# Will this change to a Trainium2 kernel pass its check?

The kernel runs 3 model parts in a row (whispe, codegen350, persimmon) on the 8 cores of one Trainium2 chip. It is written with Tile and Bass and kept as a source tree under src/, which a build step joins into one file. The check builds it, runs it in the instruction-level simulator with the race detector on, and compares the outputs with a reference. The source before the change passes.

## The change

~~~diff
--- a/src/codegen350/loads.py
+++ b/src/codegen350/loads.py
@@ -1,5 +1,5 @@
 from src.common.stream import by_chunk, chunked, gated
-BEHIND = {8: "r_mix0"}
+BEHIND = {8: "r_h1"}
 def loads(K):
     m, w = K.mem, lambda n: K.ins["codegen350_" + n]
     wu, wd = by_chunk(w("w_up")), w("w_down").rearrange("(k p) n -> p k n", p=128)
--- a/src/codegen350/order.py
+++ b/src/codegen350/order.py
@@ -15,14 +15,17 @@
     heads(K, 0)
     K.pool.wait_ge(*quadnorm.arrived(K, 4))
     before.deal(K, 2)
+    for k in (2, 3):
+        fuse.chunk(K, k)
     heads(K, 1)
     before_out.send(K, 0)
     before_out.send(K, 1)
-    for k in (2, 3):
+    for k in (4, 5):
         fuse.upper(K, k)
     ffn.up(K, 1, 0)
     ffn.gelu(K, 1, 0)
-    fuse.upper(K, 4)
+    for k in (6, 7):
+        fuse.upper(K, k)
     K.pe.wait_ge(S.rr, 4)
     K.pe.wait_ge(S.ev, 6)
     K.pe.wait_ge(S.hs, 5)
@@ -33,7 +36,7 @@
     K.act.preload_act_table_set("exp_and_others")
     K.pe.wait_ge(S.ve, 2)
     scores.maxima_row(K, HEADS, 3, 1, on_dve=True)
-    for k in (2, 3, 4):
+    for k in (4, 5, 6, 7):
         fuse.lower(K, k)
     ffn.hidden(K, 1, 0, 0)
     qkv.wait_heads(K)
@@ -56,8 +59,6 @@
             ffn.down(K, 1, n, T)
         ffn.deal(K, 1, n)
     scores.score_half(K, HEADS, 4, 0, 1, banks=(5, 6))
-    for k in (5, 6):
-        fuse.chunk(K, k)
     scores.maxima_row(K, HEADS, 4, 0, on_dve=True)
     softmax.piece(K, HEADS, 4, 0, 0)
     softmax.piece(K, HEADS, 4, 0, 1)
@@ -68,7 +69,6 @@
     softmax.values(K, HEADS, 4, 0, 0)
     softmax.values(K, HEADS, 4, 0, 1)
     ffn.mixed(K, 0)
-    fuse.chunk(K, 7)
     ffn.hidden(K, 0, 0, 0)
     ffn.hidden(K, 0, 0, 1)
     out.add(K, 1)
--- a/src/persimmon/config.py
+++ b/src/persimmon/config.py
@@ -3,9 +3,10 @@
 NAME = "persimmon_"
 CHUNKS, TILES, PIECES = 8, 8, 4
 DOWN = (2, 3, 4, 5, 6, 7, 0, 1)
+WD = [(k, n) for n in range(2) for k in (2, 4, 6)] + [(2, 2), (4, 2), (0, 0), (0, 1), (6, 2), (0, 2), (2, 3), (4, 3), (6, 3), (0, 3)]
 BLOCK = 5
 TILE0 = 20
-LOADS = [*(f"wu{c + 8 * f}" for c in range(8) for f in range(2)), *(f"wd{k}{n}" for n in range(4) for k in DOWN[::2]), "bd"]
+LOADS = [*(f"wu{c + 8 * f}" for c in range(8) for f in range(2)), *(f"wd{k}{n}" for k, n in WD), "bd"]
 def load(name):
     return len(FIRST) + len(SECOND) + LOADS.index(name)
 
--- a/src/persimmon/loads.py
+++ b/src/persimmon/loads.py
@@ -1,7 +1,7 @@
 from src.common.kit import quarter, row
 from src.common.stream import gated
-from src.persimmon.config import DOWN
-BEHIND = {0: "r_h0", 5: "r_h4", 17: "r_h5"}
+from src.persimmon.config import WD
+BEHIND = {8: "r_h3", 12: "r_h4", 24: "r_h5"}
 def loads(K):
     S, m, w = K.sem, K.mem, lambda n: K.ins["persimmon_" + n]
     wu = w("w_up").rearrange("(f j p u) n -> p (f j) u n", f=2, j=4, u=2)
@@ -9,10 +9,7 @@
     gates = {0: [(S.fu, 8)], 2: [(S.q, 9), (S.tab, 1)], 4: [(S.q, 9)], 6: [(S.zp, 3)]}
     out = [
         *[(m.wu3[:, c], wu[:, c // 2, c % 2]) for low in range(8) for c in (low, low + 8)],
-        *[
-            (m.wd3[:, k : k + 2, quarter(n, 512)], wd[:, k : k + 2, quarter(n, 512)], *gates[k])
-            for n in range(4) for k in DOWN[::2]
-        ],
+        *[(m.wd3[:, k : k + 2, quarter(n, 512)], wd[:, k : k + 2, quarter(n, 512)], *gates[k]) for k, n in WD],
         (m.bd3[:], row(w("b_down")), (S.dn, 12)),
     ]
     return gated(K, out, BEHIND)
--- a/src/whispe/order.py
+++ b/src/whispe/order.py
@@ -91,33 +91,28 @@
     for step, *what in steps:
         step(*what)
 def blocks(K):
+    oproj.turn(K, 1)
     K.pe.wait_ge(K.sem.tq4, 2)
-    consts.warm(K, 10, 0)
-    oproj.turn(K, 1)
     consts.warm(K, 5, 0)
     oproj.project(K, 1)
-    consts.warm(K, 14, 0)
+    oproj.turn(K, 2)
+    consts.warm(K, 5, 0)
+    oproj.project(K, 2)
+    quadnorm.combine(K, 1)
+    oproj.finish(K, 1)
     for m in range(4):
         ffn.up(K, 0, m)
         if m == 0:
-            quadnorm.combine(K, 1)
-            oproj.finish(K, 1)
+            quadnorm.combine(K, 2)
+            oproj.finish(K, 2)
+            quadnorm.turn(K, 1, 1)
         if m == 2:
-            quadnorm.turn(K, 1, 1)
-            oproj.turn(K, 2)
-        if m == 3:
-            oproj.project(K, 2)
+            quadnorm.turn(K, 2, 2)
     ffn.down_first(K, 0)
-    quadnorm.combine(K, 2)
-    oproj.finish(K, 2)
     pieces(K, 0)
     deal(K, 0)
     for m in range(4):
         ffn.up(K, 1, m)
-        if m == 0:
-            quadnorm.turn(K, 2, 2)
-        if m % 2:
-            fuse.chunk(K, m // 2)
     tables.widen(K)
     ffn.down_first(K, 1)
     pieces(K, 1)
@@ -134,6 +129,8 @@
             tables.turn(K)
         if m == 2:
             quadnorm.turn(K, 3, 0)
+        if m % 2:
+            fuse.chunk(K, m // 2)
     ffn.down_first(K, 2)
     out.add(K, 1)
     next_norm.read(K, 1)
~~~

## Review

The change moves fuse chunks, load gates, the persimmon w_down load order and the whispe block order. Which files make up src/?

~~~text
$ wc -l src/*
    1 src/NAME
  206 src/build.py
   11 src/codegen350/config.py
   53 src/codegen350/ffn.py
   12 src/codegen350/loads.py
    7 src/codegen350/norm.py
   97 src/codegen350/order.py
    9 src/codegen350/out.py
   69 src/codegen350/qkv.py
   28 src/codegen350/tables.py
   66 src/common/arena.py
   40 src/common/consts.py
   28 src/common/exchange.py
   40 src/common/ffn.py
   22 src/common/fold.py
   12 src/common/heads.py
   23 src/common/kit.py
   13 src/common/outputs.py
   55 src/common/quadnorm.py
   45 src/common/scores.py
   40 src/common/sems.py
   46 src/common/softmax.py
   22 src/common/stream.py
   41 src/common/vectors.py
   24 src/main.py
   10 src/persimmon/config.py
   56 src/persimmon/ffn.py
   56 src/persimmon/fuse.py
   18 src/persimmon/loads.py
    8 src/persimmon/norm.py
   30 src/persimmon/order.py
   35 src/persimmon/out.py
   52 src/schedule.py
    7 src/whispe/config.py
   38 src/whispe/ffn.py
   26 src/whispe/first_scores.py
   20 src/whispe/loads.py
   54 src/whispe/norm_in.py
   47 src/whispe/oproj.py
  148 src/whispe/order.py
    8 src/whispe/out.py
   51 src/whispe/qkv.py
 1674 total
~~~

The listing puts the streaming helpers in src/common/stream.py with 22 lines. How does gated use the BEHIND table and the semaphore gates in the order of the loads?

~~~text
$ cat -n src/common/stream.py | sed -n '1,22p'
1	from src.common.exchange import HERE
2	from src.common.sems import RING
3	def stream(K, first, loads, depth=RING):
4	    ring = K.sem.ring
5	    for k, (dst, src, *gates) in enumerate(loads, first):
6	        for gate in gates:
7	            K.sp.wait_ge(*gate)
8	        if k >= RING:
9	            K.sp.wait_ge(ring[k % RING], 16 * (k // RING))
10	        if k >= depth and depth < RING:
11	            K.sp.wait_ge(ring[(k - depth) % RING], 16 * ((k - depth) // RING + 1))
12	        K.sp.dma_start(out=dst, in_=src).then_inc(ring[k % RING], 16)
13	def gated(K, loads, behind):
14	    for at, name in behind.items():
15	        loads[at] = (*loads[at], (getattr(K.sem, name), HERE))
16	    return loads
17	def landed(K, k):
18	    return K.sem.ring[k % RING], 16 * (k // RING + 1)
19	def by_chunk(ap):
20	    return ap.rearrange("(j p u) n -> p j u n", j=4, u=2)
21	def chunked(t):
22	    return t.rearrange("p (j u) n -> p j u n", u=2)
~~~

The listing puts the whispe order in src/whispe/order.py with 148 lines. What does the second half of that file, which the change edits, hold, and what surrounds blocks?

~~~text
$ cat -n src/whispe/order.py | sed -n '70,148p'
70	    steps = [
71	        (piece, 0), (piece, 1),
72	        (values, 0), (piece, 2), (unit, 1, 1, 0),
73	        (values, 1), (piece, 3), (unit, 1, 1, 1),
74	        (values, 2), (piece, 4), (unit, 2, 0, 0),
75	        (values, 3), (piece, 5), (K.pe.wait_ge, S.colv, 2), (row, 1, 7),
76	        (values, 4), (values, 5), (mix, 0),
77	        (piece, 6), (piece, 7), (unit, 2, 0, 1),
78	        (piece, 8), (unit, 2, 1, 0), (values, 6),
79	        (values, 7), (piece, 9), (unit, 2, 1, 1),
80	        (values, 8), (piece, 10),
81	        (values, 9), (piece, 11), (oproj.turn, K, 0),
82	        (values, 10), (row, 2), (vectors.quad_tables, K),
83	        (values, 11), (mix, 1), (oproj.project, K, 0),
84	        (piece, 12), (piece, 13),
85	        (piece, 14), (norm,), (values, 12),
86	        (values, 13), (piece, 15),
87	        (values, 14), (piece, 16),
88	        (values, 15), (piece, 17), (quadnorm.turn, K, 0, 0),
89	        (values, 16), (values, 17), (mix, 2),
90	    ]
91	    for step, *what in steps:
92	        step(*what)
93	def blocks(K):
94	    K.pe.wait_ge(K.sem.tq4, 2)
95	    consts.warm(K, 10, 0)
96	    oproj.turn(K, 1)
97	    consts.warm(K, 5, 0)
98	    oproj.project(K, 1)
99	    consts.warm(K, 14, 0)
100	    for m in range(4):
101	        ffn.up(K, 0, m)
102	        if m == 0:
103	            quadnorm.combine(K, 1)
104	            oproj.finish(K, 1)
105	        if m == 2:
106	            quadnorm.turn(K, 1, 1)
107	            oproj.turn(K, 2)
108	        if m == 3:
109	            oproj.project(K, 2)
110	    ffn.down_first(K, 0)
111	    quadnorm.combine(K, 2)
112	    oproj.finish(K, 2)
113	    pieces(K, 0)
114	    deal(K, 0)
115	    for m in range(4):
116	        ffn.up(K, 1, m)
117	        if m == 0:
118	            quadnorm.turn(K, 2, 2)
119	        if m % 2:
120	            fuse.chunk(K, m // 2)
121	    tables.widen(K)
122	    ffn.down_first(K, 1)
123	    pieces(K, 1)
124	    deal(K, 1)
125	    out.add(K, 0)
126	    next_norm.read(K, 0)
127	    for m in range(4):
128	        ffn.up(K, 2, m)
129	        if m == 0:
130	            quadnorm.combine(K, 3)
131	            next_norm.finish(K, 0)
132	            fuse.columns(K)
133	        if m == 1:
134	            tables.turn(K)
135	        if m == 2:
136	            quadnorm.turn(K, 3, 0)
137	    ffn.down_first(K, 2)
138	    out.add(K, 1)
139	    next_norm.read(K, 1)
140	    pieces(K, 2)
141	    quadnorm.combine(K, 4)
142	    next_norm.finish(K, 1)
143	def pieces(K, b):
144	    for n, T in ffn.PIECES:
145	        ffn.down(K, b, n, T)
146	def deal(K, b):
147	    for n in range(2):
148	        ffn.deal(K, b, n)
~~~

Among the open hazards are early wd3 loads and whispe turn ahead of tq4. Which banks and waits does oproj use?

~~~text
$ cat -n src/whispe/oproj.py | sed -n '1,47p'
1	from src.common import quadnorm
2	from src.common.softmax import mix
3	from src.common.exchange import HERE, deal_tokens
4	from src.common.kit import ALU, BF, quarter, rows_of
5	from src.common.stream import landed
6	from src.whispe.config import HEADS, load
7	def deal_mix(K, b):
8	    S, m = K.sem, K.mem
9	    mix(K, HEADS, b, b)
10	    K.pool.wait_ge(S.mix, b + 1)
11	    deal_tokens(K, m.mixg[:, b], m.mix[:, b], S.r_mix[b])
12	def turn(K, b):
13	    S, m = K.sem, K.mem
14	    out = quadnorm.chain_bank(K, b).bitcast(BF)[:, 640:896]
15	    if b == 0:
16	        K.pe.wait_ge(S.mq, 2)
17	    elif b == 1:
18	        K.pe.wait_ge(S.mix, 3)
19	    else:
20	        K.pe.wait_ge(S.hs, 1)
21	    K.pe.wait_ge(S.r_mix[b], HERE)
22	    for s in range(8):
23	        ins = K.pe.transpose(out[:, 32 * s : 32 * s + 32], m.mixg[:, b, s, :], m.ident[0:32, 0:32])
24	    ins.then_inc(S.mt, 1)
25	    K.dve.wait_ge(S.mt, b + 1)
26	    K.dve.tensor_copy(out=m.mixgT[:, b % 2], in_=out.rearrange("p (s t) -> p s t", s=8)).then_inc(S.mg, 1)
27	def project(K, b):
28	    S, m, out = K.sem, K.mem, quadnorm.chain_bank(K, b)[:, 0:256]
29	    if b == 0:
30	        for j in range(4):
31	            K.dve.wait_ge(*landed(K, load(f"xq{j}")))
32	    K.pe.wait_ge(S.mg, b + 1)
33	    for j in range(4):
34	        K.pe.matmul(out[rows_of(j)], lhsT=m.ones[0:1, 0:32], rhs=m.bo1[0:1, quarter(j)], start=True, stop=False)
35	    for s in range(8):
36	        if b == 0 and s % 2 == 0:
37	            K.pe.wait_ge(*landed(K, load(f"wo{s // 2}")))
38	        for j in range(4):
39	            ins = K.pe.matmul(out[rows_of(j)], lhsT=m.mixgT[:, b % 2, s, :], rhs=m.wo1[:, s, quarter(j)], start=False, stop=s == 7)
40	    ins.then_inc(S.zp, 1)
41	    K.dve.wait_ge(S.zp, b + 1)
42	    K.dve.tensor_tensor(out=m.z[:, b, :], in0=out, in1=m.xq[:, b, :], op=ALU.add).then_inc(S.zc, 1)
43	    K.dve.wait_ge(S.zc, b + 1)
44	    quadnorm.read(K, b, m.z[:, b, :])
45	def finish(K, b):
46	    m = K.mem
47	    quadnorm.finish(K, b, m.z[:, b, :], m.tableq[:, 0, :], m.tableq[:, 1, :], tables=(K.sem.tq4, 2))
~~~

oproj.turn and project both write chain_bank(b); turn(2) waits on PE for S.hs 1, now ahead of every ffn.up in blocks. zp rises once per project. Which bank does chain_bank give, and what does quadnorm wait for and increment?

~~~text
$ cat -n src/common/quadnorm.py | sed -n '1,55p'
1	from src.common.exchange import HERE, gather
2	from src.common.kit import ALU, BF, EPS
3	DV0 = 12
4	def chain_bank(K, q):
5	    return K.mem.bank(7 if q in (0, 2) else 6)
6	def read(K, q, src):
7	    S, st, mv = K.sem, K.mem.stat[:, q, :], K.mem.mv[:, q, :]
8	    K.dve.bn_stats(out=st, in_=src).then_inc(S.dv, 1)
9	    K.dve.wait_ge(S.dv, DV0 + 4 * q + 1)
10	    K.dve.bn_aggr(out=mv, in_=st).then_inc(S.dv, 1)
11	    K.dve.wait_ge(S.dv, DV0 + 4 * q + 2)
12	    K.dve.scalar_tensor_tensor(out=mv[:, 1:2], in0=mv[:, 0:1], scalar=mv[:, 0:1], in1=mv[:, 1:2], op0=ALU.mult, op1=ALU.add).then_inc(S.cmb, 1)
13	def combine(K, q):
14	    S, m = K.sem, K.mem
15	    K.pe.wait_ge(S.cmb, q + 1)
16	    K.pe.matmul(chain_bank(K, q)[:, 256:258], lhsT=m.quad[:].rearrange("k j t -> k (j t)"), rhs=m.mv[:, q, :], start=True, stop=True).then_inc(S.cmo, 1)
17	def finish(K, q, src, gain=None, bias=None, tables=None):
18	    S, m = K.sem, K.mem
19	    mom = chain_bank(K, q)[:, 256:258]
20	    cent, out, var, rstd = m.cent[:, q % 2, :], m.hq[:, q % 2, :], m.var[:, q : q + 1], m.rstd[:, q : q + 1]
21	    K.dve.wait_ge(S.cmo, q + 1)
22	    K.dve.tensor_scalar(out=var, in0=mom[:, 0:1], scalar1=mom[:, 0:1], scalar2=mom[:, 1:2], op0=ALU.mult, op1=ALU.subtract).then_inc(S.dv, 1)
23	    K.dve.wait_ge(S.dv, DV0 + 4 * q + 3)
24	    K.dve.tensor_scalar(out=var, in0=var, scalar1=-1.0, scalar2=EPS, op0=ALU.mult, op1=ALU.add).then_inc(S.vr, 1)
25	    K.pool.wait_ge(S.vr, q + 1)
26	    K.pool.tensor_tensor(out=rstd, in0=var, in1=m.half[:], op=ALU.pow).then_inc(S.pw, 1)
27	    if gain is not None:
28	        if tables:
29	            K.dve.wait_ge(*tables)
30	        K.dve.scalar_tensor_tensor(out=cent, in0=src, scalar=mom[:, 0:1], in1=gain, op0=ALU.subtract, op1=ALU.mult).then_inc(S.dv, 1)
31	        K.dve.wait_ge(S.dv, DV0 + 4 * q + 4)
32	    K.dve.wait_ge(S.pw, q + 1)
33	    if q >= 2:
34	        K.dve.wait_ge(S.tq, q - 1)
35	    if gain is not None:
36	        K.dve.scalar_tensor_tensor(out=out, in0=cent, scalar=rstd, in1=bias, op0=ALU.mult, op1=ALU.add).then_inc(S.hq, 1)
37	    else:
38	        K.dve.tensor_scalar(out=out, in0=src, scalar1=mom[:, 0:1], scalar2=rstd, op0=ALU.subtract, op1=ALU.mult).then_inc(S.hq, 1)
39	def turn(K, q, slot):
40	    S, m = K.sem, K.mem
41	    out = chain_bank(K, q).bitcast(BF)[:, 640:896]
42	    K.pe.wait_ge(S.hq, q + 1)
43	    for u in range(2):
44	        t = K.pe.transpose(out[:, 128 * u : 128 * u + 128], m.hq[:, q % 2, u:256:2], m.ident[:])
45	    t.then_inc(S.tq, 1)
46	    K.act.wait_ge(S.tq, q + 1)
47	    K.act.copy(out=m.hT[:, q, :], in_=out).then_inc(S.hs, 1)
48	    K.pool.wait_ge(S.hs, q + 1)
49	    gather(K, m.every[:, slot], m.hT[:, q, :], S.r_h[q])
50	def gathered(K, slot, c):
51	    j, u = divmod(c, 2)
52	    at = 32 * (4 * u + j)
53	    return K.mem.every[:, slot, :, at : at + 32]
54	def arrived(K, q):
55	    return K.sem.r_h[q], HERE
~~~

chain_bank gives bank 7 for 0 and 2, bank 6 otherwise. quadnorm.read(2) waits S.dv DV0+9 on DVE, and the change puts project(2), which calls it, ahead of finish(1), which adds to S.dv. Which lines of src raise or wait on S.dv?

~~~text
$ grep -rnE '\bdv\b|DV0' src
src/common/quadnorm.py:3:DV0 = 12
src/common/quadnorm.py:8:    K.dve.bn_stats(out=st, in_=src).then_inc(S.dv, 1)
src/common/quadnorm.py:9:    K.dve.wait_ge(S.dv, DV0 + 4 * q + 1)
src/common/quadnorm.py:10:    K.dve.bn_aggr(out=mv, in_=st).then_inc(S.dv, 1)
src/common/quadnorm.py:11:    K.dve.wait_ge(S.dv, DV0 + 4 * q + 2)
src/common/quadnorm.py:22:    K.dve.tensor_scalar(out=var, in0=mom[:, 0:1], scalar1=mom[:, 0:1], scalar2=mom[:, 1:2], op0=ALU.mult, op1=ALU.subtract).then_inc(S.dv, 1)
src/common/quadnorm.py:23:    K.dve.wait_ge(S.dv, DV0 + 4 * q + 3)
src/common/quadnorm.py:30:        K.dve.scalar_tensor_tensor(out=cent, in0=src, scalar=mom[:, 0:1], in1=gain, op0=ALU.subtract, op1=ALU.mult).then_inc(S.dv, 1)
src/common/quadnorm.py:31:        K.dve.wait_ge(S.dv, DV0 + 4 * q + 4)
src/common/sems.py:7:    dv cmb cmo vr pw hq tq hs
src/whispe/norm_in.py:10:    ins.then_inc(S.dv, 1)
src/whispe/norm_in.py:11:    K.dve.wait_ge(S.dv, 2 * i + 1)
src/whispe/norm_in.py:12:    K.dve.bn_aggr(out=mv, in_=st.rearrange("p g s -> p (g s)")).then_inc(S.dv, 1)
src/whispe/norm_in.py:13:    K.dve.wait_ge(S.dv, 2 * i + 2)
~~~

The list is complete: S.dv is raised in quadnorm.py lines 8, 10, 22, 30 and norm_in.py lines 10, 12, two per index i there. How many indices does norm_in run, so that S.dv stands at a known count before project(0)?

~~~text
$ cat -n src/whispe/norm_in.py | sed -n '1,54p'
1	from src.common.kit import ACT, ALU, BF, EPS, block
2	from src.common.stream import landed
3	from src.whispe.config import load
4	def stats(K, i):
5	    S, m = K.sem, K.mem
6	    st, mv, rstd = m.stat1[:, i], m.mv1[:, i, :], m.rstd1[:, i : i + 1]
7	    K.dve.wait_ge(*landed(K, load(f"x{i}")))
8	    for g in range(2):
9	        ins = K.dve.bn_stats(out=st[:, g, :], in_=m.x[:, i, 512 * g : 512 * g + 512])
10	    ins.then_inc(S.dv, 1)
11	    K.dve.wait_ge(S.dv, 2 * i + 1)
12	    K.dve.bn_aggr(out=mv, in_=st.rearrange("p g s -> p (g s)")).then_inc(S.dv, 1)
13	    K.dve.wait_ge(S.dv, 2 * i + 2)
14	    K.dve.tensor_scalar(out=rstd, in0=mv[:, 1:2], scalar1=EPS, scalar2=None, op0=ALU.add).then_inc(S.st, 1)
15	    K.pool.wait_ge(S.st, i + 1)
16	    K.pool.tensor_tensor(out=rstd, in0=rstd, in1=m.half[:], op=ALU.pow).then_inc(S.pw1, 1)
17	def normalize(K, i):
18	    S, m = K.sem, K.mem
19	    K.dve.wait_ge(S.pw1, i + 1)
20	    x = m.x[:, i, :]
21	    K.dve.tensor_scalar(out=x, in0=x, scalar1=m.mv1[:, i, 0:1], scalar2=m.rstd1[:, i : i + 1], op0=ALU.subtract, op1=ALU.mult).then_inc(S.nrm, 1)
22	def turned(K, b):
23	    return K.mem.bank(2 * (b % 2), 2).bitcast(BF).rearrange("p (c t) -> p c t", c=8)
24	def turn(K, i):
25	    S, m, b = K.sem, K.mem, i // 2
26	    K.pe.wait_ge(S.nrm, i + 1)
27	    if b == 2 and i % 2 == 0:
28	        K.pe.wait_ge(S.hev, 8)
29	    for c in range(8):
30	        j, u = divmod(c, 2)
31	        at = 128 * (i % 2)
32	        ins = K.pe.transpose(turned(K, b)[:, c, at : at + 128], m.x[:, i, 256 * j + u : 256 * (j + 1) : 2], m.ident[:])
33	    ins.then_inc(S.tr, 1)
34	def gain(K, b):
35	    S, m = K.sem, K.mem
36	    engines = (K.act,) if b < 2 else (K.act, K.dve)
37	    K.act.wait_ge(S.colv, 1)
38	    for eng in engines:
39	        eng.wait_ge(S.tr, 2 * b + 2)
40	    for c in range(8):
41	        j, u = divmod(c, 2)
42	        g, bias = m.cola[:, u, j : j + 1], m.cola[:, u, 4 + j : 5 + j]
43	        out, src = m.h1[:, c, block(b)], turned(K, b)[:, c, :]
44	        if b == 2 and c >= 4:
45	            K.dve.tensor_scalar(out=out, in0=src, scalar1=g, scalar2=bias, op0=ALU.mult, op1=ALU.add).then_inc(S.hevv, 1)
46	        else:
47	            K.act.activation(out=out, in_=src, func=ACT.Identity, scale=g, bias=bias).then_inc(S.hev, 1)
48	def wait_chunk(K, b, c):
49	    if b < 2:
50	        K.pe.wait_ge(K.sem.hev, 8 * b + c + 1)
51	    elif c >= 4:
52	        K.pe.wait_ge(K.sem.hevv, c - 3)
53	    else:
54	        K.pe.wait_ge(K.sem.hev, 16 + c + 1)
~~~

Does src/schedule.py or anything in it reorder instructions, which decides whether the program order on DVE stands?

~~~text
$ cat -n src/schedule.py | sed -n '1,52p'
1	from src.codegen350 import config as second
2	from src.codegen350 import loads as second_loads
3	from src.codegen350 import order as codegen350
4	from src.common import consts, quadnorm, stream, vectors
5	from src.common.exchange import SENT
6	from src.common.outputs import landed_rows, store
7	from src.persimmon import config as third
8	from src.persimmon import loads as third_loads
9	from src.persimmon import order as persimmon
10	from src.persimmon.out import landed_on
11	from src.whispe import config as first
12	from src.whispe import loads as first_loads
13	from src.whispe import order as whispe
14	def prelude(K):
15	    consts.first_vectors(K)
16	    consts.units(K)
17	    consts.masks(K)
18	def weights(K):
19	    stream.stream(K, 0, first_loads.first_loads(K))
20	    whispe_weights = first_loads.loads(K)
21	    stream.stream(K, first.load("wo0"), whispe_weights[:2])
22	    vectors.small_loads(K)
23	    stream.stream(K, first.load("wo2"), whispe_weights[2:])
24	    stream.stream(K, first.load("xq0"), first_loads.own_tokens(K))
25	    stream.stream(K, second.load("wq"), second_loads.loads(K))
26	    stream.stream(K, third.load("wu0"), third_loads.loads(K))
27	    K.sp.wait_ge(*quadnorm.arrived(K, 5))
28	    landed_rows(K, K.sp, (0, 1), K.sem.got0)
29	def finish(K):
30	    S = K.sem
31	    K.pool.wait_ge(S.sent, 15 * SENT)
32	    K.pool.wait_ge(S.sent_y, 9 * 8)
33	    K.pool.wait_ge(S.sent_p0, 6 * SENT)
34	    K.pool.wait_ge(S.sent_p1, 4 * SENT)
35	    landed_on(K, K.dve, 1)
36	    landed_on(K, K.dve, 2)
37	    landed_on(K, K.act, 3)
38	    K.pool.nop().then_inc(S.fin, 1)
39	    K.act.nop().then_inc(S.fin, 1)
40	def layers(K):
41	    S, m = K.sem, K.mem
42	    prelude(K)
43	    done = {(S.got0, 1): [K.y0[:, :]], (S.got0b, 1): [K.y0b[:, :]], (S.got1, 1): [K.y1[:, :]], **{(S.got2[n], 1): [K.y2[n][:, :]] for n in range(4)}, (S.fin, 2): [*(t[:] for t in m.placed), m.psum[:]]}
44	    with K.tc.tile_critical(name="layers", done=done):
45	        weights(K)
46	        whispe.heads(K)
47	        whispe.rounds(K)
48	        whispe.blocks(K)
49	        codegen350.layer(K)
50	        persimmon.layer(K)
51	        finish(K)
52	    store(K)
~~~

norm_in.stats adds two to S.dv for each i; those lines do not show how many i, and schedule.py calls blocks and the layers in plain order. Which callers are in the first part of the whispe order, and what does norm do before blocks?

~~~text
$ cat -n src/whispe/order.py | sed -n '1,70p'
1	from src.codegen350 import norm as next_norm
2	from src.codegen350 import tables
3	from src.common import consts, exchange, quadnorm, scores, softmax, vectors
4	from src.persimmon import fuse
5	from src.whispe import ffn, first_scores, norm_in, oproj, out, qkv
6	from src.whispe.config import HEADS
7	def heads(K):
8	    K.act.preload_act_table_set("exp_and_others")
9	    keep_columns = vectors.first_columns(K)
10	    consts.warm(K, 44, 6)
11	    stats(K, 0)
12	    for i in (0, 1):
13	        norm_in.normalize(K, i)
14	        norm_in.turn(K, i)
15	    keep_columns()
16	    consts.warm(K, 12, 6)
17	    stats(K, 1)
18	    norm_in.gain(K, 0)
19	    for i in (2, 3):
20	        norm_in.normalize(K, i)
21	        norm_in.turn(K, i)
22	    stats(K, 2)
23	    qkv.project(K, 0)
24	    norm_in.gain(K, 1)
25	    keep(K, 0)
26	    for i in (4, 5):
27	        norm_in.normalize(K, i)
28	        norm_in.turn(K, i)
29	    qkv.project(K, 1)
30	    norm_in.gain(K, 2)
31	    keep(K, 1)
32	    qkv.project_qk(K, 2)
33	    first_scores.part(K, 0)
34	    qkv.project_v(K, 2)
35	    keep(K, 2)
36	    exchange.hello(K)
37	    K.pe.wait_ge(K.sem.hevv, 4)
38	    first_scores.part(K, 1)
39	    K.pe.wait_ge(K.sem.qe, 9)
40	    K.pe.wait_ge(K.sem.aug, 12)
41	    scores.score_unit(K, HEADS, 1, 1, 0, 0, (K.sem.hev, 20))
42	    scores.score_unit(K, HEADS, 1, 1, 0, 1, (K.sem.mp, 3))
43	    consts.warm(K, 4, 6)
44	    scores.maxima_row(K, HEADS, 0, 0)
45	    vectors.later_vectors(K)
46	    consts.warm(K, 7, 6)
47	def stats(K, b):
48	    for i in (2 * b, 2 * b + 1):
49	        norm_in.stats(K, i)
50	def keep(K, b):
51	    for x in range(3):
52	        qkv.keep(K, b, x)
53	def rounds(K):
54	    S = K.sem
55	    def piece(n):
56	        softmax.piece(K, HEADS, n // 6, n // 6, n % 6)
57	    def values(n):
58	        softmax.values(K, HEADS, n // 6, n // 6, n % 6)
59	    def unit(r, T, h):
60	        scores.score_unit(K, HEADS, r, r, T, h)
61	    def row(r, bank=None):
62	        scores.maxima_row(K, HEADS, r, r, bank=bank)
63	    def mix(b):
64	        if b == 0:
65	            exchange.wait_hello(K)
66	        oproj.deal_mix(K, b)
67	    def norm():
68	        quadnorm.combine(K, 0)
69	        oproj.finish(K, 0)
70	    steps = [
~~~

Those lines show stats for i 0 to 5, so S.dv stands at 12, and finish(0) inside norm before blocks; the deadlock on dv looks open. A second hazard: oproj.turn(1) now writes bank 6 ahead of the tq4 wait. Which bank does vectors.quad_tables write, and who raises tq4 after reading it?

~~~text
$ cat -n src/common/vectors.py | sed -n '1,41p'
1	from src.common.kit import BF, row, rows_of
2	LANDED = 14 * 16
3	def small_loads(K):
4	    m, ins = K.mem, K.ins
5	    quads = ("whispe_g_m", "whispe_b_m", "codegen350_g_a", "codegen350_b_a")
6	    loads = [(m.vecq[rows_of(a)][0:4], ins[n].rearrange("(j c) -> j c", j=4)) for a, n in enumerate(quads)]
7	    at = 0
8	    for n in ("whispe_b_up", "codegen350_b_up", "persimmon_b_up", "persimmon_g_m", "persimmon_b_m"):
9	        src = ins[n].rearrange("(r c) -> r c", c=256)
10	        loads.append((m.vecb[at : at + src.shape[0]], src))
11	        at += src.shape[0]
12	    loads += [(m.bo1[:], row(ins["whispe_b_o"])), (m.bd12[0:1], row(ins["whispe_b_down"])), (m.bd12[32:33], row(ins["codegen350_b_down"]))]
13	    loads += [(t[:], ins["codegen350_" + n].rearrange("(i p) f -> p i f", p=128)) for t, n in ((m.rcos, "cos"), (m.rsin, "sin"))]
14	    for dst, src in loads:
15	        K.sp.dma_start(out=dst, in_=src).then_inc(K.sem.small, 16)
16	def columns(K, raw, n):
17	    out = K.mem.bank(7).bitcast(BF)
18	    for v in range(4):
19	        part = raw[:, v:256:2] if v < 2 else raw[:, 128 * (v - 2) : 128 * (v - 1)]
20	        ins = K.pe.transpose(out[:, 32 * v : 32 * v + n], part, K.mem.ident[0:n, 0:n])
21	    ins.then_inc(K.sem.col, 1)
22	    return out[:, 0:128].rearrange("p (v r) -> p v r", v=4)[:, :, 0:n]
23	def first_columns(K):
24	    src = columns(K, K.mem.veca, 9)
25	    def keep():
26	        K.dve.wait_ge(K.sem.col, 1)
27	        K.dve.tensor_copy(out=K.mem.cola[:], in_=src).then_inc(K.sem.colv, 1)
28	    return keep
29	def quad_tables(K):
30	    S, m = K.sem, K.mem
31	    K.pe.wait_ge(S.mx, 12)
32	    for a in range(4):
33	        K.pe.matmul(m.bank(a)[:, 0:256], lhsT=m.spread[rows_of(a)][0:4], rhs=m.vecq[rows_of(a)][0:4], start=True, stop=True).then_inc(S.tp4, 1)
34	    for a in (0, 2):
35	        K.act.wait_ge(S.tp4, a + 2)
36	        K.act.copy(out=m.tableq[:, a : a + 2, :], in_=m.bank(a, 2).rearrange("p (a c) -> p a c", a=2)[:, :, 0:256]).then_inc(S.tq4, 1)
37	def later_vectors(K):
38	    K.pe.wait_ge(K.sem.small, LANDED)
39	    src = columns(K, K.mem.vecb, 24)
40	    K.dve.wait_ge(K.sem.col, 2)
41	    K.dve.tensor_copy(out=K.mem.colb[:], in_=src).then_inc(K.sem.colv, 1)
~~~

quad_tables writes banks 0 to 3 on PE and ACT raises tq4 after copying them, so tq4 does not name bank 6 or 7. Which banks do softmax values and mix use, and what precedes S.mix 3 that turn(1) still waits for?

~~~text
$ cat -n src/common/softmax.py | sed -n '1,46p'
1	from src.common.kit import ACT, ALU
2	SCALE = 0.125
3	def piece(K, A, r, b, k):
4	    S, m, n, f = K.sem, K.mem, A.piece0[r] + k, A.first(b, k)
5	    bank = m.bank(4 + n % 2)
6	    if k == 0:
7	        K.pe.wait_ge(S.mq, r + 1)
8	    if n >= 2:
9	        K.pe.wait_ge(S.ex, n - 1)
10	    diagonal = A.causal and 128 * k >= 256 * b
11	    for h in range(2):
12	        at = 256 * h + f
13	        ins = K.pe.matmul(bank[:, at : 256 * h + 256], lhsT=m.ka[:, h, 128 * k : 128 * k + 128], rhs=m.qa[:, h, 256 * b + f : 256 * b + 256], start=True, stop=not diagonal)
14	        if diagonal:
15	            ins = K.pe.matmul(bank[:, at : at + 128], lhsT=m.ident[:], rhs=m.mask_kq[:], start=False, stop=True)
16	    ins.then_inc(S.s2, 1)
17	    K.act.wait_ge(S.s2, n + 1)
18	    if n >= 4:
19	        K.act.wait_ge(S.av, n - 3)
20	    both = bank.rearrange("k (h q) -> k h q", h=2)
21	    K.act.activation(out=m.pT[:, n % 4, :, f:256], in_=both[:, :, f:256], func=ACT.Exp, scale=SCALE).then_inc(S.ex, 1)
22	def values(K, A, r, b, k):
23	    S, m, n = K.sem, K.mem, A.piece0[r] + k
24	    bank = m.bank(A.mix_bank)
25	    K.pe.wait_ge(S.ex, n + 1)
26	    if k == 0 and r:
27	        K.pe.wait_ge(S.mix, r)
28	        if r == 4:
29	            K.pe.wait_ge(S.mg, 4)
30	    for T in range(2):
31	        if A.causal and 128 * k >= 256 * b + 128 * (T + 1):
32	            continue
33	        for h in range(2):
34	            ins = K.pe.matmul(
35	                bank[:, 65 * (2 * T + h) : 65 * (2 * T + h) + 65], lhsT=m.pT[:, n % 4, h, 128 * T : 128 * T + 128], rhs=m.v[:, k, h, :],
36	                start=(k, T, h) == (0, 0, 0), stop=k == A.chunks(b) - 1, skip_group_check=True,
37	            )
38	    ins.then_inc(S.av, 1)
39	def mix(K, A, r, b):
40	    S, m = K.sem, K.mem
41	    rows = m.bank(A.mix_bank)[:, 0:260].rearrange("q (g c) -> q g c", g=4)
42	    K.dve.wait_ge(S.av, A.piece0[r] + A.chunks(b))
43	    K.dve.reciprocal(out=m.rsum[:].unsqueeze(2), in_=rows[:, :, 64:65]).then_inc(S.rs, 1)
44	    K.dve.wait_ge(S.rs, r + 1)
45	    out = m.mix[:, r].rearrange("q T (h c) -> q (T h) c", h=2)
46	    K.dve.tensor_tensor(out=out, in0=rows[:, :, 0:64], in1=m.rsum[:].unsqueeze(2).broadcast_to([128, 4, 64]), op=ALU.mult).then_inc(S.mix, 1)
~~~

mix reads A.mix_bank on DVE and raises S.mix with its last read, which turn(1) waits for as mix 3; piece uses banks 4 and 5. Which bank is mix_bank for whispe?

~~~text
$ cat -n src/whispe/config.py | sed -n '1,7p'
1	from src.common.heads import Attention
2	NAME = "whispe_"
3	BLOCKS, TILES, CHUNKS = 3, 6, 8
4	HEADS = Attention(keys=768, causal=False, piece0={0: 0, 1: 6, 2: 12}, score_banks=(0, 2), mix_bank=6)
5	LOADS = "x0 x1 wq x2 x3 wk wv x4 x5 wo0 wo1 wo2 wo3 wu0 wu1 wd0 wd1 xq0 xq1 xq2 xq3".split()
6	def load(name):
7	    return LOADS.index(name)
~~~

mix_bank is 6, so mix 3 covers the last read of bank 6 before turn(1). The codegen350 loads hold item 8 behind one receive semaphore; schedule.py lines 25-26 put the persimmon loads after it. The dv hazard now rests on whether instructions inside the layers block stay in program order on DVE. Does the check stop on S.dv in project(2), as 19 against 21 suggests?

## Verdict

1. The change puts oproj.project(2) before quadnorm.combine(1) and oproj.finish(1) in blocks, moves fuse chunks, and reorders persimmon loads.
2. S.dv is a shared running count, raised in norm_in.py lines 10, 12 and quadnorm.py lines 8, 10, 22, 30 (complete grep), each on DVE. norm_in.stats runs for i 0 to 5: 6 x 2 = 12. read(0) and finish(0), with gain, add 2 + 2, giving 16.
3. Before: read(1) gave 18, finish(1) gave 20, and bn_stats of read(2) gave 21, meeting line 9 for q = 2: 12 + 8 + 1 = 21.
4. Now: read(1) gives 18, bn_stats of read(2) gives 19, then DVE waits for 21. The two missing increments are in finish(1), behind that wait on DVE. schedule.py puts blocks in a tile_critical body, so DVE likely keeps this order and stops.
5. finish(1) never raises hq 2, so turn(1,1) sends no r_h1. The loads from codegen350 index 8 on, and the persimmon loads after them, then never start, so the early wd3 loads are not reached. Their own hazards remain open beyond that point.
6. turn(1) before tq4: tq4 covers banks 0 to 3; bank 6's last reader is covered by mix 3. turn(2) waits for hs 1, raised by turn(0,0) in rounds.
7. The dv wait weighs most: a deadlock.

Forecast: deadlock.

## The check

~~~text
tile_stack_whispe_codegen350_persimmon.py: 40 modules, 1504 lines
E   concourse.bass_interp.DeadlockException: Deadlock detected!
Core 1 deadlocked waiting for Sem189 (r_h1), sem=0 is_ge 16 in I-282
Core 1 deadlocked waiting for Sem139 (tq), sem=1 is_ge 2 in I-1360
Core 1 deadlocked waiting for Sem136 (vr), sem=1 is_ge 2 in I-1324
Core 1 deadlocked waiting for Sem133 (dv), sem=19 is_ge 21 in I-1314
Core 1 deadlocked waiting for Sem134 (cmb), sem=2 is_ge 3 in I-1343
(cores stuck: [0, 1, 2, 3, 4, 5, 6, 7]; every core's waits and its program are in check.log)
1 failed
~~~

## Finding the cause

The check stopped as counted: DVE holds dv 19 against 21, and r_h1 never arrives. The likely cure is to put project(2) behind finish(1). Which lines name banks or bank numbers, so that banks 6 and 7 stay free of ffn writes in the new order?

~~~text
$ grep -rnE 'bank\(|banks=|bank=' src
src/common/arena.py:65:    def bank(self, i, n=1):
src/common/consts.py:40:        K.pe.matmul(K.mem.bank(bank)[:, 0:128], lhsT=K.mem.ident[:], rhs=K.mem.ident[:], start=True, stop=True)
src/common/vectors.py:17:    out = K.mem.bank(7).bitcast(BF)
src/common/vectors.py:33:        K.pe.matmul(m.bank(a)[:, 0:256], lhsT=m.spread[rows_of(a)][0:4], rhs=m.vecq[rows_of(a)][0:4], start=True, stop=True).then_inc(S.tp4, 1)
src/common/vectors.py:36:        K.act.copy(out=m.tableq[:, a : a + 2, :], in_=m.bank(a, 2).rearrange("p (a c) -> p a c", a=2)[:, :, 0:256]).then_inc(S.tq4, 1)
src/common/fold.py:4:    S, m, out = K.sem, K.mem, K.mem.bank(6)[:, 0:256]
src/common/fold.py:19:    K.dve.tensor_tensor(out=m.y[:, f, :], in0=m.bank(6)[:, 0:256], in1=residual, op=ALU.add).then_inc(S.yq, 1)
src/common/quadnorm.py:4:def chain_bank(K, q):
src/common/quadnorm.py:5:    return K.mem.bank(7 if q in (0, 2) else 6)
src/common/quadnorm.py:16:    K.pe.matmul(chain_bank(K, q)[:, 256:258], lhsT=m.quad[:].rearrange("k j t -> k (j t)"), rhs=m.mv[:, q, :], start=True, stop=True).then_inc(S.cmo, 1)
src/common/quadnorm.py:19:    mom = chain_bank(K, q)[:, 256:258]
src/common/quadnorm.py:41:    out = chain_bank(K, q).bitcast(BF)[:, 640:896]
src/common/ffn.py:4:    return K.mem.bank(t % 4 // 2)[:, 256 * (t % 2) : 256 * (t % 2) + 256]
src/common/ffn.py:6:    return K.mem.bank(d - 14 if d in (14, 15) else 2 + d % 4)
src/common/scores.py:2:def score_half(K, A, r, b, T, banks=None, after=None):
src/common/scores.py:6:    out = [m.bank(banks[h], 2 if A.keys > 512 else 1) for h in range(2)]
src/common/scores.py:26:    q0, out = 256 * b + 128 * T, m.bank(A.score_banks[h], 2)
src/common/scores.py:34:def maxima_row(K, A, r, b, bank=None, on_dve=False):
src/common/scores.py:36:    out = m.bank(4 + n % 2 if bank is None else bank).bitcast(BF)[64:65, 0:512]
src/common/softmax.py:5:    bank = m.bank(4 + n % 2)
src/common/softmax.py:24:    bank = m.bank(A.mix_bank)
src/common/softmax.py:41:    rows = m.bank(A.mix_bank)[:, 0:260].rearrange("q (g c) -> q g c", g=4)
src/whispe/config.py:4:HEADS = Attention(keys=768, causal=False, piece0={0: 0, 1: 6, 2: 12}, score_banks=(0, 2), mix_bank=6)
src/whispe/norm_in.py:23:    return K.mem.bank(2 * (b % 2), 2).bitcast(BF).rearrange("p (c t) -> p c t", c=8)
src/whispe/order.py:61:    def row(r, bank=None):
src/whispe/order.py:62:        scores.maxima_row(K, HEADS, r, r, bank=bank)
src/whispe/first_scores.py:14:                m.bank(BANKS[T][h])[:, 0 : k1 - k0], lhsT=m.qn[heads(h), 128 * T : 128 * T + 128], rhs=m.kn[heads(h), k0:k1], start=True, stop=True
src/whispe/qkv.py:6:    return K.mem.bank(4 + b % 2)
src/whispe/qkv.py:8:    return K.mem.bank(6 + b % 2)[:, 0:256]
src/whispe/oproj.py:14:    out = quadnorm.chain_bank(K, b).bitcast(BF)[:, 640:896]
src/whispe/oproj.py:28:    S, m, out = K.sem, K.mem, quadnorm.chain_bank(K, b)[:, 0:256]
src/persimmon/fuse.py:40:                    m.bank(n)[32 * g : 32 * g + 32], lhsT=m.bcol[:, c, :], rhs=m.wu3[:, c, 512 * n : 512 * n + 512], start=s == 0, stop=s == 3
src/persimmon/fuse.py:45:        K.act.copy(out=m.brow[:, 512 * n : 512 * n + 512], in_=m.bank(n)).then_inc(S.be, 1)
src/persimmon/fuse.py:47:    S, m, out = K.sem, K.mem, K.mem.bank(7)[:, 0:8]
src/persimmon/out.py:8:    S, m, out = K.sem, K.mem, K.mem.bank(6 + n % 2)[:, 0:128]
src/codegen350/config.py:6:HEADS = Attention(keys=512, causal=True, piece0={3: 18, 4: 22}, score_banks=(2, 3), mix_bank=7)
src/codegen350/tables.py:17:    out = m.bank(7).bitcast(BF)
src/codegen350/order.py:32:    scores.score_half(K, HEADS, 3, 1, 0, banks=(5, 6))
src/codegen350/order.py:56:    scores.score_half(K, HEADS, 4, 0, 0, banks=(5, 6))
src/codegen350/order.py:61:    scores.score_half(K, HEADS, 4, 0, 1, banks=(5, 6))
(45 lines in all)
~~~

common/ffn.py lines 4 and 6 give ffn banks 0 to 5. The persimmon loads should now run past the stop: which wd loads do the down products wait for, and in which order?

~~~text
$ cat -n src/persimmon/ffn.py | sed -n '1,56p'
1	from src.common import ffn, quadnorm
2	from src.common.exchange import HERE, deal_rows
3	from src.common.kit import ACT, ALU, halves_first
4	from src.common.stream import landed
5	from src.persimmon.config import BLOCK, CHUNKS, DOWN, TILE0, load
6	def hid(K):
7	    return K.mem.hid[:].rearrange("p b m t -> p (b m) t")
8	SLOTS = 3
9	def up(K, m):
10	    if m == 0:
11	        K.pe.wait_ge(K.sem.fu, CHUNKS)
12	        K.pe.wait_ge(*quadnorm.arrived(K, 5))
13	    ffn.up(K, TILE0 + m, m, K.mem.w3, CHUNKS, lambda c: quadnorm.gathered(K, 2, c))
14	def relu(K, m):
15	    S, mem, t = K.sem, K.mem, TILE0 + m
16	    K.act.wait_ge(S.up, t + 2 - t % 2)
17	    if m == 0:
18	        K.act.wait_ge(S.bu, 1)
19	    if m >= 4:
20	        K.act.wait_ge(S.sq, m - 3)
21	    r = mem.relu3[:, m % 4, :]
22	    K.act.activation(out=r, in_=ffn.slot_of(K, t), func=ACT.Relu, bias=mem.bup3[:, m : m + 1]).then_inc(S.ge, 1)
23	    K.dve.wait_ge(S.ge, t + 1)
24	    if m == 0:
25	        K.dve.wait_ge(S.dn, 20)
26	    split = r.rearrange("q (s T p) -> q s T p", T=2, s=8)
27	    K.dve.tensor_tensor(out=halves_first(hid(K)[:, m, :]), in0=split, in1=split, op=ALU.mult).then_inc(S.sq, 1)
28	def wait_weights(K, n, T, half):
29	    if T == 0:
30	        for k in DOWN[4 * half : 4 * half + 4 : 2]:
31	            K.pe.wait_ge(*landed(K, load(f"wd{k}{n}")))
32	def down_first(K, n, T):
33	    if (n, T) == (0, 0):
34	        K.pe.wait_ge(K.sem.sq, 6)
35	    wait_weights(K, n, T, 0)
36	    ffn.down(K, BLOCK, n, T, terms(K)[:4], stop=False)
37	def terms(K):
38	    return [(hid(K)[:, k, :], K.mem.wd3[:, k, :]) for k in DOWN]
39	def down(K, n, T):
40	    S, mem = K.sem, K.mem
41	    if (n, T) == (0, 0):
42	        K.pe.wait_ge(S.sq, 8)
43	    wait_weights(K, n, T, 1)
44	    ffn.down(K, BLOCK, n, T, terms(K)[4:], start=False)
45	    part = mem.part[:].rearrange("p T a c -> p T (a c)")
46	    sent = [(S.sent_p0, 96), (S.sent_p1, 64)] if n == 0 else []
47	    cols = slice(512 * n, 512 * n + 512)
48	    ffn.keep(K, BLOCK, n, T, part[:, T, cols], sent)
49	    if T == 1:
50	        if n >= SLOTS:
51	            K.pool.wait_ge(S.r_c[n - SLOTS], HERE)
52	        K.pool.wait_ge(S.ea, 2 * BLOCK + n + 1)
53	        K.pool.wait_ge(S.ev, 2 * BLOCK + n + 1)
54	        deal_rows(K, landing(K, n), part[:, :, cols], S.r_l[n], S.sent)
55	def landing(K, n):
56	    return K.mem.pe[:, 1:3].rearrange("q s T c -> q (s T c)").rearrange("q (n T c) -> q n T c", n=4, T=2)[:, n % SLOTS]
~~~

The down products wait for each wd load by name. The wd3 loads with k = 2 wait for tab 1. Which instructions of tables.py read wide and raise tab, and what guards bank 7 there?

~~~text
$ cat -n src/codegen350/tables.py | sed -n '1,28p'
1	from src.codegen350.config import AUG0
2	from src.common.kit import BF
3	from src.common.vectors import LANDED
4	def widen(K):
5	    S, m = K.sem, K.mem
6	    K.pool.wait_ge(S.aug, AUG0)
7	    K.pool.wait_ge(S.small, LANDED)
8	    for x, raw in enumerate((m.rcos, m.rsin)):
9	        K.pool.memset(m.wide[:, x], 1.0 - x).then_inc(S.t2, 1)
10	        K.pool.wait_ge(S.t2, x + 1)
11	        for h in range(2):
12	            for e in range(2):
13	                ins = K.pool.tensor_copy(out=m.wide[:, x, :, 64 * h + e : 64 * h + 32 : 2], in_=raw[:])
14	    ins.then_inc(S.t2, 1)
15	def turn(K):
16	    S, m = K.sem, K.mem
17	    out = m.bank(7).bitcast(BF)
18	    K.pe.wait_ge(S.t2, 3)
19	    K.pe.wait_ge(S.hs, 3)
20	    for x in range(2):
21	        for i in range(4):
22	            at = 512 * x + 128 * i
23	            ins = K.pe.transpose(out[:, at : at + 128], m.wide[:, x, i, :], m.ident[:])
24	    ins.then_inc(S.tab, 1)
25	    K.dve.wait_ge(S.tab, 1)
26	    for x, table in enumerate((m.cos, m.sin)):
27	        ins = K.dve.tensor_copy(out=table[:], in_=out[:, 512 * x : 512 * x + 512])
28	    ins.then_inc(S.colv, 1)
~~~

What does exchange gather wait for, and how is a receive semaphore such as r_h1 raised, since turn(2,2) now sends before up(0, 3) reads slot 0 of every?

~~~text
$ cat -n src/common/exchange.py | sed -n '1,28p'
1	from concourse.libnrt import dma_engine_bitmask_d2d
2	from concourse.replica_groups import get_cc_xor_peer_info
3	from src.common.kit import CORES
4	HERE, PLACED, SENT = 16, 64, 16
5	def hello(K):
6	    K.pool.remote_sem_update_broadcast(K.sem.hello, K.sem.sent, bir_kernel_barrier=CORES)
7	def wait_hello(K):
8	    K.pool.wait_ge(K.sem.hello, HERE)
9	def credit(K, sem):
10	    K.pool.remote_sem_update_broadcast(sem, K.sem.sent)
11	def _send(K, dst, src, arrival, sent, **pattern):
12	    K.pool.remote_dma_broadcast_einops(dst, src, remote_sem=arrival, local_sem=sent, **pattern)
13	def gather(K, dst, src, arrival):
14	    _send(K, dst, src, arrival, K.sem.sent, repeat="R p f -> S p R f")
15	def deal_tokens(K, dst, src, arrival):
16	    _send(K, dst, src, arrival, K.sem.sent, rearrange="R (S p) T c -> S (T p) R c")
17	def deal_rows(K, dst, src, arrival, sent):
18	    _send(K, dst, src, arrival, sent, rearrange="R (S p) T f -> S (R p) T f")
19	def place_rows(K, dst, src, arrival):
20	    rows = dst.rearrange("(R t) (j c) -> R j t c", R=8, j=4)
21	    for arm in K.nc.gpsimd.switch_core_id(n=128):
22	        rank = arm.logical % 8
23	        to = get_cc_xor_peer_info(arm.logical, rank, node_id_4=arm.node_id_4)
24	        K.pool.remote_dma(
25	            rows[rank], src, remote_sem=arrival, local_sem=K.sem.sent_y, pid=to.peer_pid, routing_id=to.peer_routing_id, dma_engine_mask=dma_engine_bitmask_d2d()
26	        )
27	        if rank:
28	            K.pool.nop().then_inc(arrival, PLACED)
~~~

tables.turn waits t2 3 and hs 3 on PE and raises tab with its last read of wide; gather sends with r_h as arrival. No second cycle was seen in these lines. Does the check pass once project(2) follows finish(1) in blocks?

The message names dv at 19 where DVE needs 21. That wait is quadnorm.py line 9 for q = 2: DV0 12 + 4 x 2 + 1 = 21. The count before blocks is 16; read(1) in project(1) makes it 18, and bn_stats of read(2) makes it 19. The two missing increments are lines 22 and 30 in finish(1), which the change to src/whispe/order.py placed after oproj.project(2), so they stand behind the blocked wait on DVE. The other stuck waits follow: Pool waits for vr 2, which finish(1) raises at line 24; ACT waits for tq 2 (line 46), which turn(1,1) raises; PE waits for cmb 3 (line 15), which read(2) raises at line 12 behind the blocked wait; SP waits for r_h1, sent by quadnorm.turn(1,1), which needs hq 2 from finish(1).

~~~diff
--- a/src/whispe/order.py
+++ b/src/whispe/order.py
@@ -97,9 +97,9 @@
     oproj.project(K, 1)
     oproj.turn(K, 2)
     consts.warm(K, 5, 0)
-    oproj.project(K, 2)
     quadnorm.combine(K, 1)
     oproj.finish(K, 1)
+    oproj.project(K, 2)
     for m in range(4):
         ffn.up(K, 0, m)
         if m == 0:
~~~

The dv wait of read(2) should then find 18 + 2 + 1 = 21 and pass, so the run should go beyond blocks. The check likely passes; what stays open is the early w_down loads and the moved fuse chunks, which have not yet run.

~~~text
tile_stack_whispe_codegen350_persimmon.py: 40 modules, 1504 lines
Relative error of output 0 in the simulator: 3.332e-03
Relative error of output 1 in the simulator: 4.742e-03
Relative error of output 2 in the simulator: 5.692e-03
1 passed
~~~

The fix was run again with one part left out at a time (lines of the changed kernel):
- src/whispe/order.py:100: needed; without it: E   concourse.bass_interp.WorkerRaceCondition: Worker process crashed during simulation: 1 (exit code 1), 2 (exit code 1), 3 (exit code 1), 4 (exit code 1), 5 (exit code 1), 6 (exit code 1), 7 (exit c
- src/whispe/order.py:103: needed; without it: E   concourse.bass_interp.DeadlockException: Deadlock detected!

## Why

In src/whispe/order.py the change placed oproj.project(2) before oproj.finish(1). project(2) calls quadnorm.read(2), whose DVE wait at src/common/quadnorm.py line 9 needs dv at 12 + 4 x 2 + 1 = 21. The increments at lines 22 and 30 of finish(1) came behind that wait on DVE, so dv stood at 19; the deadlock message prints 19 against 21. Pool's vr 2 is raised in finish(1), and PE's cmb 3 at line 12 of read(2), both behind the same wait. The next version moved only project(2), to after finish(1), and passed.

With the dv counts fixed per q, the source before the change and the version that passed had finish(1) ahead of project(2); the version that deadlocked had project(2) first.

Read before the verdict: src/common/stream.py:1-22, src/whispe/order.py:70-148, src/whispe/oproj.py:1-47, src/common/quadnorm.py:1-55, src/whispe/norm_in.py:1-54, src/schedule.py:1-52, src/whispe/order.py:1-70, src/common/vectors.py:1-41, src/common/softmax.py:1-46, src/whispe/config.py:1-7.
